# Will this change to a Trainium2 kernel pass its check?

The kernel runs 3 model parts in a row (pythia, phi, minicpm) on the 8 cores of one Trainium2 chip. It is written with Tile and Bass and kept as a source tree under src/, which a build step joins into one file. The check builds it, runs it in the instruction-level simulator with the race detector on, and compares the outputs with a reference. The source before the change passes.

## The change

~~~diff
--- a/src/minicpm/plan.py
+++ b/src/minicpm/plan.py
@@ -65,8 +65,8 @@
     hold(FFN, FFN, psend=[P, CORES, NB], fin=[P, NB]),
     hold(FFN, FFN, precv=[P, CORES, NB], y=[B, D]),
     banks(AHEAD, AHEAD, vectors=5),
-    banks(FRONT, FRONT, w_uk_turned=(5, 7), x_turned=(3, 2), q=(6, 4), rms=7, q_sum=2, latent=3, absorbed=(0, 1), rotated=7),
-    banks(FRONT, FRONT, rope_turned=(5, 4)),
+    banks(FRONT, FRONT, w_uk_turned=(5, 7), x_turned=(3, 2), q=(6, 4), rms=7, q_sum=2, latent=3, absorbed=(1, 4), rotated=7),
+    banks(FRONT, FRONT, rope_turned=(0, 5)),
     banks(TRAVEL, SCORES, early_turned=(6, 0, 1, 5, 3, 4, 2, 6)),
     banks(SCORES, SCORES, lat_turned=(4, 5, 6, 7)),
     banks(SCORES, SCORES, newest=(6, 7), newest_turned=4, newest_scores=4, q_turned=(5, 0, 1)),
--- a/src/minicpm/queries.py
+++ b/src/minicpm/queries.py
@@ -106,6 +106,8 @@
     new_latent_constants(env)
 def run(env, scratch, beside):
     transpose_w_uk(env)
+    for pair in range(2):
+        rot_transposes(env, pair)
     row_squares(env, env.ssum[:], env.x[:], scratch)
     transpose_x(env)
     project(env, range(KT_D))
@@ -116,8 +118,6 @@
     absorb_w_uk(env)
     send_queries(env)
     travelling = env.exchange.mark()
-    for pair in range(2):
-        rot_transposes(env, pair)
     beside()
     for pair in range(2):
         rot_evacuations(env, pair, "va")
~~~

## Review

The diff moves rot_transposes ahead of row_squares in run of src/minicpm/queries.py and changes the PSUM banks of absorbed and rope_turned in plan.py. What do the functions of queries.py read and write, and on which engines?

~~~text
$ cat -n src/minicpm/queries.py | sed -n '1,80p'
1	from src.common.base import ACT, ALU, AX, F32, P
2	from src.common.evacuate import copy, scale
3	from src.common.norm import inverse_root, row_squares
4	from src.common.vectors import row_to_all_by_pe
5	from src.minicpm.config import (
6	    B, BL, C, CORES, D, EPS, H, HE, HL, HQ, KT_D, KV, Q_BANKS, ROT, ROW, ROW_COS, ROW_END, ROW_GC, ROW_SIN, WQ_CHUNKS,
7	)
8	from src.minicpm.exchanges import send_new_latent, send_queries
9	from src.minicpm.keys import new_latent_rows, rot_evacuations, rot_transposes
10	def first_constants(env):
11	    env.dve.memset(env.ones[:], 1.0)
12	    for row in (ROW_COS, ROW_SIN):
13	        copy(env.dve, env.rows[:, row + 16 : row + 32], env.rows[:, row : row + 16])
14	def constants(env):
15	    env.pool.memset(env.qr[:], 0.0)
16	    env.pool.memset(env.qe[:], 0.0)
17	    env.pool.memset(env.cm[:], 1.0)
18	    env.dve.memset(env.mhalf[:], -0.5)
19	    copy(env.dve, env.rep[:].rearrange("p (g b) -> p g b", g=4), env.identf[0:B, 0:B].unsqueeze(1).to_broadcast([B, 4, B]))
20	def _rows_everywhere(env):
21	    return env.vectors[:, 16 : 16 + ROW_END]
22	def rope_constants(env):
23	    dve, ident = env.dve, env.ident
24	    cols = env.vectors = env.bank("vectors", [P, 512])
25	    row_to_all_by_pe(env, _rows_everywhere(env), env.rows[:, 0:ROW_END], env.ones)
26	    for n, row in enumerate((ROW_COS, ROW_SIN)):
27	        env.mm(cols[64:96, n : n + 1], env.rows[:, row : row + 32], env.ones[0:1, 0:1])
28	    dve.tensor_copy(env.cs[64:96, :], cols[64:96, 0:2])
29	    q = slice(64, 96)
30	    cos, sin = env.cs[q, 0:1], env.cs[q, 1:2]
31	    dve.tensor_scalar(env.nsin[q, :], sin, -1.0, None, ALU.mult)
32	    dve.tensor_scalar(env.rope[q, :], ident[q, 64:96], cos, None, ALU.mult)
33	    dve.scalar_tensor_tensor(env.rope[q, 0:16], ident[q, 80:96], env.nsin[q, :], env.rope[q, 0:16], ALU.mult, ALU.add)
34	    dve.scalar_tensor_tensor(env.rope[q, 16:32], ident[q, 64:80], sin, env.rope[q, 16:32], ALU.mult, ALU.add)
35	def new_latent_constants(env):
36	    dve, pool, ident = env.dve, env.pool, env.ident
37	    small = ident[0:B, 0:B].rearrange("p (r i) -> p r i", i=BL)
38	    dve.tensor_reduce(env.mask[:], small, AX.X, ALU.add)
39	    with env.nc.allow_low_precision("sums of one-hot rows are exact"):
40	        dve.tensor_reduce(env.sel4[:], small.rearrange("p r i -> p i r"), AX.X, ALU.add)
41	    pool.tensor_copy(env.sel[:], env.sel4[:].unsqueeze(2).to_broadcast([B, BL, 64]))
42	    rows = _rows_everywhere(env)
43	    cos, sin = rows[0:B, ROW_COS : ROW_COS + ROT], rows[0:B, ROW_SIN : ROW_SIN + ROT]
44	    m7 = env.mask[:, CORES - 1 : CORES]
45	    dve.tensor_scalar(env.m7[:, 0:1], m7, -1.0, None, ALU.mult)
46	    dve.tensor_scalar(env.cm[:, KV - ROT :], cos, -1.0, m7, ALU.add, ALU.mult)
47	    dve.tensor_scalar(env.cm[:, KV - ROT :], env.cm[:, KV - ROT :], 1.0, None, ALU.add)
48	    dve.tensor_scalar(env.sm[:, 0:16], sin[:, 0:16], env.m7[:, 0:1], None, ALU.mult)
49	    dve.tensor_scalar(env.sm[:, 16:32], sin[:, 0:16], m7, None, ALU.mult)
50	    copy(env.act, env.gcb[:], rows[:, ROW_GC : ROW_GC + C])
51	    pool.tensor_copy(env.idp[:], ident[:].rearrange("p (s m) -> p s m", s=2)[:, :, 0:H])
52	def stacked_identities(env):
53	    with env.nc.allow_low_precision("sums of one-hot rows are exact"):
54	        env.dve.tensor_reduce(env.s4[:], env.ident[:].rearrange("p (g b) -> p b g", g=4), AX.X, ALU.add)
55	def transpose_x(env):
56	    for half in range(2):
57	        out = env.whole16("x_turned", half)[:, 0 : 10 * B].rearrange("p (t b) -> p t b", b=B)
58	        tiles = slice(10 * half, 10 * half + 10)
59	        for t in range(10):
60	            env.tr(out[:, t, :], env.x[:, 10 * half + t :: KT_D], env.ident[0:B, 0:B])
61	        gain = env.gat[:, tiles].unsqueeze(2).to_broadcast([P, 10, B])
62	        env.dve.tensor_tensor(env.xt[:, tiles, :], out, gain, ALU.mult)
63	def rms_of_x(env):
64	    squares = env.whole("rms")[:, 0:1]
65	    env.mm(squares, env.rep[:], env.ssum[:], start=True)
66	    inverse_root(env, env.ra[:], squares, D, EPS, env.mhalf)
67	def transpose_w_uk(env):
68	    for c in range(2):
69	        out = env.whole16("w_uk_turned", c)[0:HE, 0 : HL * P].rearrange("e (h p) -> e h p", h=HL)
70	        for h in range(HL):
71	            env.tr(out[:, h, :], env.wuk[:, c, HE * h : HE * h + HE], env.ident[:])
72	        copy(env.act, env.wukt[:, :, c, :].bitcast(F32), out.bitcast(F32))
73	def project(env, tiles):
74	    for t in tiles:
75	        (w, at), rows = env.cut("wq", WQ_CHUNKS, t), slice(32 * (t % 4), 32 * (t % 4) + 32)
76	        for i, (a, b) in enumerate(Q_BANKS):
77	            env.mm(env.whole("q", i)[rows, 0 : b - a], env.xt[:, t, :], w[:, at, a:b], start=t < 4)
78	def partial_sums_to_sbuf(env):
79	    for i, (engine, (a, b)) in enumerate(zip((env.dve, env.act), Q_BANKS)):
80	        copy(engine, env.qpart[:, a:b], env.whole("q", i)[:, 0 : b - a])
~~~

Lines 55 to 80 show transpose_w_uk with an act copy, transpose_x with dve, project into bank tiles q. What order does run give, and what does absorb_w_uk use?

~~~text
$ cat -n src/minicpm/queries.py | sed -n '78,135p'
78	def partial_sums_to_sbuf(env):
79	    for i, (engine, (a, b)) in enumerate(zip((env.dve, env.act), Q_BANKS)):
80	        copy(engine, env.qpart[:, a:b], env.whole("q", i)[:, 0 : b - a])
81	def add_partial_sums(env):
82	    q, down = env.whole("q_sum")[0:HQ, 0 : HL * B], env.whole("latent")[0:B, 0:KV]
83	    for h in range(HL):
84	        env.mm(q[:, B * h : B * h + B], env.qpart[:, HQ * h : HQ * h + HQ], env.s4[:], start=h == 0)
85	    env.mm(down, env.s4[:], env.qpart[:, HL * HQ :], start=True)
86	    copy(env.dve, env.qt[:], q)
87	    env.act.activation(env.kvsend[:], down, ACT.Copy, scale=env.ra[0:B])
88	def absorb_w_uk(env):
89	    dst = env.qsend[:, 0 : HL * ROW].rearrange("b (h c) -> b h c", c=ROW)
90	    where = [(0, 0), (0, 1), (0, 2), (1, 0), (1, 1)]
91	    for h, (bank, g) in enumerate(where):
92	        out = env.whole("absorbed", bank)[32 * g : 32 * g + 32, 0:C]
93	        env.mm(out, env.qt[0:HE, B * h : B * h + B], env.wukt[:, h].rearrange("e k c -> e (k c)"), start=True)
94	    for h in range(HL):
95	        out = env.whole("rotated")[0:B, ROT * h : ROT * h + ROT]
96	        env.mm(out, env.qt[64:96, B * h : B * h + B], env.rope[64:96, :], start=h == 0)
97	    for h, (bank, g) in enumerate(where):
98	        rows = slice(32 * g, 32 * g + 32)
99	        scale(env.dve if bank == 0 else env.act, dst[:, h, 0:C], env.whole("absorbed", bank)[rows, 0:C], env.ra[rows])
100	    turned = env.whole("rotated")[0:B, 0 : HL * ROT].rearrange("b (h r) -> b h r", r=ROT)
101	    scale(env.act, dst[:, :, C:ROW], turned, env.ra[0:B])
102	def ahead(env):
103	    constants(env)
104	    rope_constants(env)
105	    stacked_identities(env)
106	    new_latent_constants(env)
107	def run(env, scratch, beside):
108	    transpose_w_uk(env)
109	    row_squares(env, env.ssum[:], env.x[:], scratch)
110	    transpose_x(env)
111	    project(env, range(KT_D))
112	    partial_sums_to_sbuf(env)
113	    rms_of_x(env)
114	    add_partial_sums(env)
115	    send_new_latent(env)
116	    absorb_w_uk(env)
117	    send_queries(env)
118	    travelling = env.exchange.mark()
119	    for pair in range(2):
120	        rot_transposes(env, pair)
121	    beside()
122	    for pair in range(2):
123	        rot_evacuations(env, pair, "va")
124	    new_latent_rows(env)
125	    return travelling
~~~

The first file shows the callers; the bodies of rot_transposes and rot_evacuations are imported from src/minicpm/keys.py. Which inputs do they read, and which bank tiles do they write?

~~~text
$ cat -n src/minicpm/keys.py | sed -n '1,80p'
1	from src.common.base import ALU, F32, P
2	from src.common.evacuate import copy
3	from src.common.norm import inverse_root, row_squares
4	from src.minicpm.config import B, C, CORES, EPS, KEYS, KV, ROT
5	def rot_transposes(env, pair):
6	    for n in range(8):
7	        slots = env.numbered("rot", pair)[:, 4 * n : 4 * n + 4, :].rearrange("p t r -> p (t r)")
8	        env.tr(env.whole16("rope_turned", pair)[:, P * n : P * n + P], slots, env.ident[:])
9	def rot_evacuations(env, pair, engines):
10	    src = env.whole16("rope_turned", pair).rearrange("p (u n i s) -> p u i n s", u=2, n=4, i=2)
11	    dst = env.rott[:, 8 * pair : 8 * pair + 8, :].rearrange("p (i n) (s u) -> p u i n s", i=2, u=2)
12	    for u in range(2):
13	        copy(env.engine(engines[u]), dst[:, u], src[:, u])
14	def _half(half):
15	    return [4 * n + 2 * half + j for n in range(4) for j in range(2)]
16	def k_turned(env, i):
17	    return env.numbered("kt", i % KEYS)
18	def lat_transposes(env, i, half, banks):
19	    for n, t in enumerate(_half(half)):
20	        words = env.numbered("lat", i)[:, t, :].bitcast(F32)
21	        for g, b in enumerate(banks):
22	            rows = slice(64 * g, 64 * g + 64)
23	            last = env.tr(b[:, 64 * n : 64 * n + 64], words[rows, :], env.identf[rows, rows])
24	    return last
25	def lat_evacuations(env, i, half, engines, banks):
26	    words = k_turned(env, i)[:].rearrange("w t p k -> w t (p k)").bitcast(F32)
27	    dst = words.rearrange("w (n h j) p -> w h n j p", h=2, j=2)[:, half]
28	    return [
29	        copy(env.engine(e), dst[:, :, :, 64 * g : 64 * g + 64], b[:].rearrange("w (n j s) -> w n j s", j=2, s=64))
30	        for g, (e, b) in enumerate(zip(engines, banks))
31	    ]
32	def latents(env, i, half, engines):
33	    banks = env.next_whole("lat_turned", 2)
34	    lat_transposes(env, i, half, banks)
35	    lat_evacuations(env, i, half, engines, banks)
36	def early_latents(env, i):
37	    banks = [env.next_whole("early_turned", 2) for _ in range(2)]
38	    step = lambda half: (
39	        lambda: lat_transposes(env, i, half, banks[half]), lambda: lat_evacuations(env, i, half, "va", banks[half]), [],
40	    )
41	    finished, read = [k_turned(env, i), *banks[0], *banks[1]], [env.numbered("lat", i), env.identf]
42	    env.pipeline.run([step(0), step(1)], 2, [env.dve, env.act], finished, name=f"early_latents{i}", read=read)
43	def new_latent_rows(env):
44	    pool, raw, rope = env.pool, env.kvrecv, KV - ROT
45	    pool.tensor_tensor(env.nrow[:], raw[:], env.cm[:], ALU.mult)
46	    pool.tensor_tensor(env.nturn[:, 0:16], raw[:, rope + 16 : KV], env.sm[:, 0:16], ALU.mult)
47	    pool.tensor_tensor(env.nturn[:, 16:32], raw[:, rope : rope + 16], env.sm[:, 16:32], ALU.mult)
48	    pool.tensor_tensor(env.nrow[:, rope:], env.nrow[:, rope:], env.nturn[:], ALU.add)
49	    spread = [B, CORES, KV]
50	    row, mask = env.nrow[:].unsqueeze(1).to_broadcast(spread), env.mask[:].unsqueeze(2).to_broadcast(spread)
51	    pool.tensor_tensor(env.dexp[:], row, mask, ALU.mult)
52	def new_latent(env):
53	    rows = [env.whole("newest", pair)[:, 0 : C + ROT] for pair in range(2)]
54	    for pair in range(2):
55	        sel = env.sel[:, 2 * pair : 2 * pair + 2, :].rearrange("q s m -> q (s m)")
56	        env.mm(rows[pair], sel, env.dexp[:].rearrange("q r j -> q (r j)"), start=True)
57	    for pair in range(2):
58	        row_squares(env, env.ssq[:, pair : pair + 1], rows[pair][:, 0:C], env.squares[:])
59	    inverse_root(env, env.rst[:], env.ssq[:], C, EPS, env.mhalf)
60	    for pair in range(2):
61	        copy(env.act, env.nlat[:, pair, C:], rows[pair][:, C:])
62	def new_latent_values(env):
63	    for pair in range(2):
64	        row, rms = env.whole("newest", pair)[:, 0:C], env.rst[:, pair : pair + 1]
65	        env.dve.scalar_tensor_tensor(env.nlat[:, pair, 0:C], row, rms, env.gcb[:], ALU.mult, ALU.mult)
66	def new_latent_columns(env):
67	    columns = env.whole("newest_turned")[:, 384:396]
68	    for pair in range(2):
69	        for n, cols in enumerate((slice(0, C, 2), slice(1, C, 2), slice(C + ROT - P, C + ROT))):
70	            out = columns[:, 6 * pair + 2 * n : 6 * pair + 2 * n + 2]
71	            env.mm(out, env.nlat[:, pair, cols], env.ident[:, 0:P:64], start=pair == 0 and n == 0)
72	    copy(env.dve, env.ncol[:].rearrange("p a b -> p (a b)"), columns)
73	def new_scores(env):
74	    out = env.whole("newest_scores")[:]
75	    for s in range(2):
76	        rows = slice(64 * s, 64 * s + 64)
77	        for pair in range(2):
78	            for n in range(2):
79	                col = env.ncol[:, pair, 2 * n + s : 2 * n + s + 1]
80	                env.mm(out[rows, pair : pair + 1], env.qe[:, n, 2 * pair + s, :], col, start=pair == 0 and n == 0)
~~~

The diff edits src/minicpm/plan.py at lines 68 and 69. What other bank entries share banks 0, 1, 4 and 5, and how are phases declared?

~~~text
$ cat -n src/minicpm/plan.py | sed -n '1,80p'
1	from src.common.arena import banks, by_cut, each, hold, stream
2	from src.common.base import F32, P
3	from src.minicpm.config import (
4	    B, BL, C, CORES, D, FL, H, HE, HL, HQ, KEYS, KT_D, KT_F, KV, NB, NL, QW, REM, ROT, ROW, ROW_END, ST,
5	    WD_CHUNKS, WG_CHUNKS, WG_FROM, WQ_CHUNKS,
6	)
7	GIVEN, EARLY, CACHE, AHEAD, FRONT, TRAVEL, SCORES, CONTEXT, MIX, FFN = (
8	    "phi.qk", "phi.v", "phi.down", "phi.last",
9	    "minicpm.queries", "minicpm.travel", "minicpm.scores", "minicpm.context", "minicpm.mix", "minicpm.ffn",
10	)
11	def w_gate_up(n0, n1):
12	    return dict(list(by_cut("wg", WG_CHUNKS, lambda n: [P, 2, n, FL]).items())[n0:n1])
13	def w_down(n0, n1):
14	    return dict(list(by_cut("wd", WD_CHUNKS, lambda n: [P, n, D]).items())[n0:n1])
15	def pairs(**shapes):
16	    return {k: v for name, shape in shapes.items() for k, v in each(name, [shape] * 2).items()}
17	PLAN = [
18	    hold(GIVEN, TRAVEL, late=True, x=[B, D]),
19	    hold(EARLY, MIX, xs=[B, NL]),
20	    stream(GIVEN, FRONT, gat=[P, KT_D], rows=[1, ROW_END]),
21	    stream(GIVEN, FRONT, **by_cut("wq", WQ_CHUNKS, lambda n: [P, n, QW]), wuk=[P, 2, HL * HE]),
22	    stream(EARLY, FRONT, rot0=[P, 32, ROT], rot1=[P, 32, ROT]),
23	    stream(EARLY, CONTEXT, **{f"lat{i}": [P, ST, C] for i in range(2)}),
24	    stream(CACHE, CONTEXT, **{f"lat{i}": [P, ST, C] for i in range(2, BL)}),
25	    stream(CACHE, MIX, wuv=[P, 2, H, HE]),
26	    stream(AHEAD, MIX, **each("wo", [[P, 2, 5, NL]] * 2)),
27	    *(stream(f"minicpm.{stage}", FFN, **w_gate_up(i, i + 1)) for i, stage in enumerate(WG_FROM)),
28	    hold(AHEAD, FRONT, rope=[P, ROT]),
29	    hold(AHEAD, FRONT, F32, cs=[P, 2], nsin=[P, 1], rep=[B, P]),
30	    hold(AHEAD, SCORES, sel4=[B, BL], sel=[B, BL, 64], gcb=[P, C]),
31	    hold(AHEAD, CONTEXT, idp=[P, 2, H]),
32	    hold(AHEAD, SCORES, F32, mask=[B, CORES], cm=[B, KV], sm=[B, ROT], m7=[B, 2]),
33	    hold(CACHE, FFN, ones=[P, P]),
34	    hold(AHEAD, FFN, s4=[P, B]),
35	    hold(GIVEN, FFN, gmt=[P, KT_D]),
36	    hold(AHEAD, FFN, F32, mhalf=[P, BL]),
37	    hold(FRONT, FRONT, wukt=[HE, HL, 2, P], xt=[P, KT_D, B], qpart=[P, QW], qt=[HQ, HL * B]),
38	    hold(FRONT, FRONT, F32, ssum=[B, 1], ra=[P, 1]),
39	    hold(FRONT, SCORES, late=True, qsend=[B, HL * ROW], kvsend=[B, KV]),
40	    hold(AHEAD, SCORES, qe=[P, 2, BL, 64], qr=[P, BL, 64]),
41	    hold(GIVEN, SCORES, qrecv=[B, HL * ROW], kvrecv=[B, KV]),
42	    hold(GIVEN, MIX, mrecv=[P, 640]),
43	    hold(GIVEN, FFN, x2t=[P, KT_D, B]),
44	    hold(FRONT, SCORES, rott=[P, BL * 4, P]),
45	    hold(TRAVEL, SCORES, kt0=[P, ST, P, 2]),
46	    hold(SCORES, SCORES, **{f"kt{i}": [P, ST, P, 2] for i in range(1, KEYS)}),
47	    hold(FRONT, SCORES, dexp=[B, CORES, KV]),
48	    hold(FRONT, SCORES, F32, nrow=[B, KV], nturn=[B, ROT]),
49	    hold(SCORES, SCORES, squares=[P, C], ncol=[P, 2, 6]),
50	    hold(SCORES, SCORES, F32, ssq=[P, 2], rst=[P, 2]),
51	    hold(SCORES, CONTEXT, nlat=[P, 2, C + ROT]),
52	    hold(SCORES, CONTEXT, F32, snew=[P, 2]),
53	    hold(SCORES, CONTEXT, pm=[P, 8, P, 2]),
54	    hold(CONTEXT, CONTEXT, **pairs(ptw=[P, 2, 8, H, 2], dg=[P, 2, H])),
55	    hold(SCORES, CONTEXT, F32, **pairs(mx=[P, 4], m4=[P, 1], nb=[P, 1], sums=[P, 5])),
56	    hold(CONTEXT, CONTEXT, F32, **pairs(total=[P, 1], rs=[P, 1], rsb=[P, 2, H])),
57	    hold(CONTEXT, MIX, ctxt=[P, 2, BL, H]),
58	    hold(MIX, MIX, mixt=[P, 5, 4, B]),
59	    hold(MIX, MIX, late=True, mixrow=[P, 640]),
60	    hold(MIX, FFN, part=[P, NL], x2s=[B, KT_D, B]),
61	    stream(CONTEXT, FFN, **w_down(0, 1)),
62	    stream(MIX, FFN, **w_down(1, len(WD_CHUNKS)), wdr=[REM, D], wdl0=[P, D // 2], wdl1=[P, D // 2]),
63	    hold(FFN, FFN, F32, gz=[P, 224], r2=[P, 1]),
64	    hold(FFN, FFN, h2t=[P, KT_D, B], sq2=[P, KT_D, B], sqs=[P, B], hid=[P, 224], hidt=[P, KT_F, B], hidr=[REM, B]),
65	    hold(FFN, FFN, psend=[P, CORES, NB], fin=[P, NB]),
66	    hold(FFN, FFN, precv=[P, CORES, NB], y=[B, D]),
67	    banks(AHEAD, AHEAD, vectors=5),
68	    banks(FRONT, FRONT, w_uk_turned=(5, 7), x_turned=(3, 2), q=(6, 4), rms=7, q_sum=2, latent=3, absorbed=(0, 1), rotated=7),
69	    banks(FRONT, FRONT, rope_turned=(5, 4)),
70	    banks(TRAVEL, SCORES, early_turned=(6, 0, 1, 5, 3, 4, 2, 6)),
71	    banks(SCORES, SCORES, lat_turned=(4, 5, 6, 7)),
72	    banks(SCORES, SCORES, newest=(6, 7), newest_turned=4, newest_scores=4, q_turned=(5, 0, 1)),
73	    banks(SCORES, CONTEXT, scores0=(0, 1, 2, 3), scores1=(4, 5, 6, 7)),
74	    banks(CONTEXT, CONTEXT, weights0=(0, 1, 2, 3), weights1=(1, 3, 4, 5, 1, 3), context=(0, 2), spread=(2, 6)),
75	    banks(MIX, MIX, mixed=(0, 1, 2), mix_turned=(7, 0, 1, 3, 4), w_o=(2, 6), x2_turned=(3, 4)),
76	    banks(TRAVEL, TRAVEL, first_rows=(7, 4)),
77	    banks(FFN, FFN, last_rows=(2, 7)),
78	    banks(MIX, FFN, gate_up=5, sums=6),
79	    banks(FFN, FFN, squares=7, hid_turned=(0, 1, 3, 4), shares=(2, 7, 0)),
80	]
~~~

The plan puts rope_turned at banks 0 and 5 beside w_uk_turned 0 in bank 5, absorbed 1 beside q 1 in bank 4, and early_turned over banks 6, 0, 1, 5, 3, 4, 2, 6. Possible hazards: bank overlap across the call of beside, PSUM of phi still live in bank 0, and rot0 or rot1 arriving late. The plan read at lines 67 to 79 declares the minicpm banks with phase names. Which functions define banks, whole, whole16, next_whole, numbered?

~~~text
$ grep -rnE 'def (banks|bank|whole|whole16|next_whole|numbered|hold|stream|cut|mark|tr|mm|late)|^    banks\(|banks\(' src
src/pythia/norm.py:33:def transpose_group(env, tiles, k0, k1, bank="turned"):
src/pythia/head.py:37:def late(env):
src/pythia/plan.py:49:    banks(HEAD, ATTENTION, qkv=(0, 1, 2, 3, 4, 5)),
src/pythia/plan.py:50:    banks(HEAD, HEAD, warm=7, gains=6, biases=(2, 3), turned=(4, 5, 6, 7)),
src/pythia/plan.py:51:    banks(ATTENTION, ATTENTION, last_turned=(6, 7)),
src/pythia/plan.py:52:    banks(ATTENTION, UP, scores=2, probs=3, values=7, qk_turned=(0, 1, 5, 6), mix_turned=6, up_bias=6),
src/pythia/plan.py:53:    banks(UP, UP, up=(4, 5, 0, 1)),
src/pythia/plan.py:54:    banks(DOWN, LATE, down=(2, 0, 1, 4)),
src/pythia/plan.py:55:    banks(LATE, LATE, last=(0, 3, 2, 1, 4)),
src/schedule.py:116:    phi_down.run_behind(two, three.ps[phi_plan.BEHIND_BANK], minicpm_mix.two_banks(three, "first_rows"))
src/schedule.py:139:    last_rows = lambda: phi_down.finish_tile(two, 1, minicpm_mix.two_banks(three, "last_rows"), two.act)
src/common/arena.py:42:def hold(first, last, /, dtype=BF16, bufs=1, late=False, loaded=False, **shapes):
src/common/arena.py:44:def stream(first, last, /, **shapes):
src/common/arena.py:46:def banks(first, last, /, **numbers):
src/common/arena.py:86:    def bank(self, name, shape, dtype=F32):
src/common/stream.py:10:def cut_loads(env, name, cuts, pieces, only=None, rows=None):
src/common/exchange.py:52:    def mark(self):
src/common/pe.py:10:def transpose(env, pairs, by_product=False):
src/common/program.py:34:    def numbered(self, name, i):
src/common/program.py:36:    def cut(self, name, cuts, k):
src/common/program.py:39:    def bank(self, name, shape, dtype=F32):
src/common/program.py:43:    def whole(self, name, i=0):
src/common/program.py:45:    def whole16(self, name, i=0):
src/common/program.py:47:    def next_whole(self, name, count):
src/common/program.py:53:    def mm(self, out, lhsT, rhs, start=False):
src/common/program.py:55:    def tr(self, out, in_, ident):
src/common/softmax.py:13:def bank_max(env, out, scores):
src/phi/plan.py:73:    banks(BEFORE, UP, turned=(6, 7)),
src/phi/plan.py:74:    banks(UP, UP, up=(0, 1, 2, 3, 4, 5), spread=7),
src/phi/plan.py:75:    banks(QK, QK, qk=(6, 0)),
src/phi/plan.py:76:    banks(QK, V, qk_turned=(2, 7), scores=(6, 5, 0, 1)),
src/phi/plan.py:77:    banks(V, V, v=(3, 4)),
src/phi/plan.py:78:    banks(DOWN, DOWN, p_turned=(6, 0), mix=(1, 6), mix_turned=(0, 1)),
src/phi/plan.py:79:    banks(DOWN, DOWN, sums0=(7, 2, 5, 3, 4)),
src/phi/plan.py:80:    banks(LAST, LAST, sums1=(0, 6, 1)),
src/phi/attention.py:10:def transpose_qk(env, tt):
src/phi/attention.py:31:def transpose_p(env, pair):
src/minicpm/mix.py:22:def transpose_mix(env):
src/minicpm/mix.py:41:def transpose_x2(env):
src/minicpm/mix.py:51:def two_banks(env, name):
(57 lines in all)
~~~

src/phi/plan.py places sums0 in banks 7, 2, 5, 3, 4 and sums1 in 0, 6, 1, and src/schedule.py line 116 calls phi_down.run_behind. In what order does the schedule call the phi and minicpm parts?

~~~text
$ cat -n src/schedule.py | sed -n '66,145p'
66	    enter("pythia.last")
67	    stream.run("phi_third_loads", phi_loads.v_loads(two, [KS - 1]) + phi_loads.down_loads(two, range(DOWNS[0])))
68	    pythia_down.last_tile_rest(one, lambda: phi_up.ahead(two))
69	def run_phi(program, one, two, three):
70	    enter, exchange, stream = program.arena.enter, program.exchange, program.stream
71	    enter("phi.up")
72	    beside = Beside({12: pythia_down.tail(one, two.x)})
73	    phi_up.run(two, beside)
74	    enter("phi.mid")
75	    phi_up.run_mid(two, beside)
76	    enter("phi.norm")
77	    stream.run("phi_out_loads", phi_loads.out_loads(two))
78	    phi_up.run_norm(two)
79	    enter("phi.qk")
80	    exchange.settle_last()
81	    buffers = phi_exchanges.buffers(two) + minicpm_exchanges.buffers(three)
82	    exchange.open(Block(phi_exchanges.NAMES + minicpm_exchanges.NAMES, buffers, sent=0))
83	    stream.run("minicpm_first_loads", minicpm_loads.first_loads(three))
84	    phi_qkv.run_qk(two)
85	    enter("phi.v")
86	    stream.run("minicpm_early_loads", minicpm_loads.early_loads(three))
87	    phi_qkv.run_v(two)
88	    enter("phi.down")
89	    stream.run("minicpm_cache_loads", minicpm_loads.cache_loads(three))
90	    one.rows[3].store(one, ROW)
91	    stream.run("minicpm_w_uv", minicpm_loads.w_uv(three))
92	    minicpm_queries.first_constants(three)
93	    phi_down.first_tile(two)
94	    enter("phi.last")
95	    stream.run("minicpm_w_o0", minicpm_loads.w_o(three, 0), exchange.mark())
96	    minicpm_queries.ahead(three)
97	    phi_down.run_before(two, lambda rows: hand_to_minicpm(two, three, rows))
98	def hand_to_minicpm(two, three, rows):
99	    arrived = hand_over(two, "next", three.x[:], rows.unsqueeze(1), own=(two.pool, three.xs[:].unsqueeze(1)))
100	    three.stream.run("minicpm_w_o1", minicpm_loads.w_o(three, 1), two.exchange.mark())
101	    two.exchange.store(two.sp, two.rank(two.sp), two.out[0 : three.x.shape[0], :], three.x[:], row=ROW)
102	    return arrived
103	def store_last(two, after):
104	    two.stream.wait(after)
105	    two.rows[1].store(two)
106	def run_minicpm(program, one, two, three):
107	    enter, exchange, stream = program.arena.enter, program.exchange, program.stream
108	    enter("minicpm.queries")
109	    three.by_hand()
110	    gate_up = minicpm_loads.gate_up(three)
111	    stream.run("minicpm_gate_up_load0", gate_up([0]))
112	    scratch = two.recvh[:].rearrange("p r n -> p (r n)")
113	    travelling = minicpm_queries.run(three, scratch, lambda: phi_down.fold_matrices(two))
114	    enter("minicpm.travel")
115	    stream.run("minicpm_gate_up_load1", gate_up([1, 2]), travelling)
116	    phi_down.run_behind(two, three.ps[phi_plan.BEHIND_BANK], minicpm_mix.two_banks(three, "first_rows"))
117	    minicpm_keys.early_latents(three, 0)
118	    enter("minicpm.scores")
119	    stream.run("minicpm_gate_up_load3", gate_up([3]))
120	    minicpm_attention.run_scores(three)
121	    enter("minicpm.context")
122	    stream.run("minicpm_gate_up_load4", gate_up([4]) + minicpm_loads.first_down_loads(three))
123	    minicpm_attention.run_context(three)
124	    enter("minicpm.mix")
125	    def behind_x2():
126	        phi_down.send_second_tile(two)
127	        stream.run("minicpm_last_down_loads", minicpm_loads.last_down_loads(three), exchange.mark())
128	        one.rows[2].store(one, ROW)
129	        two.rows[0].store(two, ROW)
130	    minicpm_mix.run(
131	        three,
132	        lambda: phi_down.run_late(two, three.ps[phi_plan.LATE_BANK]),
133	        lambda: stream.run("minicpm_mix_down_loads", minicpm_loads.mix_down_loads(three), exchange.mark()),
134	        behind_x2,
135	    )
136	    enter("minicpm.ffn")
137	    buffers = phi_exchanges.last_buffers(two) + minicpm_exchanges.last_buffers(three)
138	    exchange.open(Block(phi_exchanges.LAST + minicpm_exchanges.LAST, buffers, sent=0))
139	    last_rows = lambda: phi_down.finish_tile(two, 1, minicpm_mix.two_banks(three, "last_rows"), two.act)
140	    minicpm_ffn.run(three, last_rows, lambda left: store_last(two, left))
~~~

The schedule passes fold_matrices as beside and calls run_behind after it. Banks phi.sums1 take 0, 6 and 1, so bank 0 has a previous owner, and the first rope_turned now follows it. Does down.py keep those sums unread past the hand-over to minicpm?

~~~text
$ cat -n src/phi/down.py | sed -n '32,111p'
32	def first_tile(env):
33	    acc = [env.bank("sums0", [P, CW]) for _ in range(CHUNKS)]
34	    steps = [(j, c) for j in range(JT) for c in range(CHUNKS)]
35	    mlp = Woven([lambda j=j, c=c: hidden_products(env, acc[c][:], 0, c, j, j + 1, first=0) for j, c in steps]).run
36	    mlp(8)
37	    transpose_p(env, 0)
38	    mlp(3)
39	    transpose_p(env, 1)
40	    mlp(4)
41	    mix_values(env, 0)
42	    mlp(2)
43	    mix_values(env, 1)
44	    prepare_residual(env)
45	    preset(env, 0)
46	    mlp(5)
47	    turn_mix(env, 0)
48	    mlp(4)
49	    turn_mix(env, 1)
50	    mlp()
51	    for c0, c1 in SHARED:
52	        rest_products(env, 0, [(acc[c][:], c) for c in range(c0, c1)], start=False)
53	        for c in range(c0, c1):
54	            mix_products(env, acc[c][:], 0, c, stop=True)
55	            take(env, 0, c, acc[c][:])
56	    scatter_head(env, env.numbered("partial", 0))
57	def take(env, tt, c, acc):
58	    out = env.numbered("partial", tt)[:, c * CW : (c + 1) * CW]
59	    return add(env.dve, out, acc, out)
60	def second_tile(env, c0, c1, banks=None):
61	    tt, chunks, (part, _) = 1, range(c0, c1), part_of(c0)
62	    partial, banks = env.numbered("partial", 1), banks or [env.bank("sums1", [P, CW]) for _ in chunks]
63	    def step(n):
64	        c, acc = chunks[n], banks[n][:]
65	        def fill():
66	            if n == 0:
67	                rest_products(env, tt, [(bank[:], c) for bank, c in zip(banks, chunks)], start=True)
68	            mix_products(env, acc, tt, c)
69	            return hidden_products(env, acc, tt, c, 0, JT, last=JT - 1)
70	        return fill, lambda: [take(env, tt, c, acc)], [banks[n]]
71	    steps = [step(n) for n in range(len(chunks))]
72	    read = [env.hid, env.numbered("mixT", tt), *weights(env, part)]
73	    env.pipeline.run(steps, len(steps), [env.dve], [partial], name=f"phi_down_{c0}", read=read)
74	def prepare_residual(env):
75	    for tt in range(TT):
76	        add_to_residual(env, env.total[tt][:], env.xres[:, tt, :], env.bsum[:])
77	def preset(env, tt):
78	    partial = env.numbered("partial", tt)
79	    env.dve.memset(partial[:], 0.0)
80	    copy(env.dve, partial[:, bass.ds(env.rank(env.dve) * NL, NL)], env.numbered("total", tt)[:])
81	def sum_head(env):
82	    sum_cores(env.dve, env.head[:], env.recvh[:], None, env.two[:], env.exchange.arrivals_only)
83	def fold_matrices(env):
84	    for tt, tok in enumerate(TOKS):
85	        select, rows = env.numbered("select", tt), tok * N_CORES
86	        env.dve.memset(select[:], 0.0)
87	        with env.nc.allow_low_precision("sums of one-hot rows are exact"):
88	            same = env.ident[0:rows, 0:rows].rearrange("p (r t) -> p t r", t=tok)
89	            env.dve.tensor_reduce(out=select[0:rows, 0:tok], in_=same, axis=AX.X, op=ALU.add)
90	def finish_tile(env, tt, accs, engine):
91	    rows, mine, at = TOKS[tt] * N_CORES, env.numbered("mine", tt), 0
92	    recv, select = env.recv[0:rows], env.numbered("select", tt)[0:rows]
93	    for acc in accs:
94	        end = at + acc.shape[1]
95	        for g in range(RUNS):
96	            part = recv[:, g * TW + at : g * TW + end]
97	            env.exchange.arrivals_only(env.mm(acc[32 * g : 32 * g + 32, :], select, part, start=True))
98	        copy(engine, mine[:, at:end], acc)
99	        at = end
100	    send_rows(env, tt)
101	def run_before(env, hand_over):
102	    preset(env, 1)
103	    sum_head(env)
104	    arrived = hand_over(env.head[:])
105	    scatter_tokens(env, 0, after=arrived)
106	    for chunks in BEFORE:
107	        second_tile(env, *chunks)
108	def run_behind(env, bank, accs):
109	    second_tile(env, *BEHIND, [bank])
110	    finish_tile(env, 0, accs, env.act)
111	def run_late(env, bank):
~~~

Another hazard is absorbed 1 over q 1 in bank 4. The remainder of arena.py holds bank and every_bank. How are the eight hand tiles made?

~~~text
$ cat -n src/common/arena.py | sed -n '80,130p'
80	            s.tile = self.make(name)
81	        s.check(name, self.stage)
82	        return s.tile
83	    def which(self, name):
84	        self.banks[name].check(name, self.stage)
85	        return self.banks[name]
86	    def bank(self, name, shape, dtype=F32):
87	        offset = self.which(name).next() * BANK
88	        return self.psum.tile(shape, dtype, name=name.replace(".", "_"), offset=offset)
89	    def every_bank(self, name):
90	        return [self.psum.tile([P, BANK // 4], F32, name=f"{name}_bank{n}", offset=n * BANK) for n in range(N_BANKS)]
91	    def finish(self):
92	        idle = [name for name, s in self.slots.items() if not s.made] + [n for n, b in self.banks.items() if not b.taken]
93	        assert not idle, f"nobody asks for {idle}"
94	    def usage(self):
95	        slots = self.slots.values()
96	        needs = [sum(s.size for s in slots if s.first <= i <= s.last) for i in range(len(STAGES))]
97	        return ", ".join(f"{stage} {n}" for stage, n in zip(STAGES, needs))
~~~

early_latents in keys.py passes banks and step functions to pipeline.run. Which waits does the pipeline place before its first write to banks 0 and 5?

~~~text
$ cat -n src/common/pipeline.py | sed -n '1,80p'
1	from src.common.evacuate import copy
2	def copied(env, fill, acc, out, tiles):
3	    return fill, lambda: [copy(env.act, out, acc)], tiles
4	class Pipeline:
5	    def __init__(self, tc):
6	        self.tc = tc
7	        self.full, self.free = tc.alloc_semaphore("pipeline_full"), tc.alloc_semaphore("pipeline_free")
8	    def alone(self, fill, finished, name):
9	        done = {}
10	        with self.tc.tile_critical(name=name, done=done):
11	            fill().then_inc(self.full, 1)
12	            done[(self.full, 1)] = finished
13	    def run(self, steps, banks, engines, finished, name, read=()):
14	        pe, counts, done = self.tc.nc.tensor, [], {}
15	        assert len(engines) == 1 or banks >= len(steps) and not any(tiles for _, _, tiles in steps), name
16	        with self.tc.tile_critical(name=name, done=done):
17	            for n, (fill, drain, tiles) in enumerate(steps):
18	                if n >= banks:
19	                    pe.wait_ge(self.free, counts[n - banks])
20	                fill().then_inc(self.full, 1)
21	                for engine in engines:
22	                    engine.wait_ge(self.full, n + 1)
23	                drained = drain()
24	                for inst in drained:
25	                    inst.then_inc(self.free, 1)
26	                counts.append((counts[-1] if counts else 0) + len(drained))
27	                done[(self.free, counts[-1])] = list(tiles)
28	            done[(self.free, counts[-1])] += finished
29	            done[(self.full, len(steps))] = list(read)
~~~

In pipeline.py the body holds waits on the free and full counts, and tile_critical is given no list of entry waits. Which page or source of the library describes tile_critical and its entry waits?

~~~text
$ grep -rnE 'tile_critical|critical section|entry wait|active_crit' docs
(library or docs, not printed)
~~~

The doc grep pointed to programming-models/02-tile.md lines 118 to 140. Does a section with done wait for earlier readers of its PSUM tiles?

~~~text
$ cat -n docs/trainium-docs/programming-models/02-tile.md | sed -n '112,172p'
(library or docs, not printed)
~~~

Line 153 says that in a section with done= Tile holds each body instruction until prior work on the tensors it touches is done; line 171 counts products of different PE row tiles that land in the same PSUM bank among what Tile does not order, in ordinary code either, and what the kernel orders in the body by a wait or a drain. qt rows 0:HE feed absorbed, rows 64:96 feed rotated. Which HE, B and C does config.py set?

~~~text
$ grep -rnE '^(HE|HL|HQ|B|C|KV|ROT|BL|H|D|Q_BANKS|QW|B,|P)\b|HE|Q_BANKS|ROT =' src/minicpm/config.py
3:B = 32
4:BL = 4
6:D = 2560
8:HL = 5
9:H = 40
10:HQ = 96
11:HE = 64
12:ROT = 32
13:C = 256
15:KV = 36
16:QW = HL * HQ + KV
17:Q_BANKS = ((0, 3 * HQ), (3 * HQ, QW))
~~~

config.py line 11 gives HE = 64, so absorbed uses PE rows 0 to 63 and rotated rows 64 to 95; they write banks 1 and 4 against bank 7, so these two share no bank.

## Verdict

1. The change traces rot_transposes before row_squares and places rope_turned in banks 0 and 5, absorbed in banks 1 and 4. The evacuations stay after beside.
2. Banks 0 and 5 must hold their contents until then. The other FRONT banks in plan.py line 68 are 3, 2, 6, 4, 7, 2, 3, 1, 4, 7, besides w_uk_turned 1 in bank 7 and w_uk_turned 0 in bank 5, which is traced and copied by act earlier. fold_matrices (down.py 83 to 89) uses no PSUM.
3. Bank 4 holds q 1 until act copies it to qpart; absorbed 1 is traced after that copy. Both are accesses to one hand tile (arena.py 89 and 90), outside a critical section.
4. Bank 0 belonged to phi.sums1; its steps (down.py 60 to 73) are traced earlier than the moved transposes and list the bank under the free count.
5. rot0 and rot1 are loaded in phi.v (schedule.py 86), ahead of this code and of x, so no cycle appears.
6. The early_latents call in schedule.py 117 takes banks 6, 0, 1, 5, and first_rows has 7, 4. By line 153 of 02-tile.md, Tile holds each body instruction of a section with done= until prior work on the tensors it touches is done.
7. By line 171 of 02-tile.md, Tile does not order products of different PE row tiles that land in the same PSUM bank. Here absorbed uses rows 0 to 63 in banks 1 and 4, rotated rows 64 to 95 in bank 7, so they share no bank. The kernel likely passes.

Forecast: passes.

## The check

~~~text
tile_stack_pythia_phi_minicpm.py: 51 modules, 3215 lines
Relative error of output 0 in the simulator: 4.098e-03
Relative error of output 1 in the simulator: 6.195e-03
Relative error of output 2 in the simulator: 7.914e-03
1 passed
~~~

## What the pass rests on

The check passed with relative errors 4.098e-03, 6.195e-03 and 7.914e-03. The safety likely rests most on bank 0 staying untouched from rot_transposes to rot_evacuations. How should the kernel fail when absorbed 0 returns to bank 0?

Putting absorbed 0 in bank 1 leaves bank 0 free, so the first rope_turned, traced before row_squares, survives until rot_evacuations. With absorbed 0 back in bank 0, absorb_w_uk writes F32 products over columns 0 to 255 in rows 0 to 95, through the same hand tile and in order, so no race should arise. The later evacuation then reads these F32 halves as BF16 keys. The low halves are arbitrary bits, some likely patterns of NaN or enormous numbers, which enter rott and then the scores of the first two batch entries.

~~~diff
--- a/src/minicpm/plan.py
+++ b/src/minicpm/plan.py
@@ -65,7 +65,7 @@
     hold(FFN, FFN, psend=[P, CORES, NB], fin=[P, NB]),
     hold(FFN, FFN, precv=[P, CORES, NB], y=[B, D]),
     banks(AHEAD, AHEAD, vectors=5),
-    banks(FRONT, FRONT, w_uk_turned=(5, 7), x_turned=(3, 2), q=(6, 4), rms=7, q_sum=2, latent=3, absorbed=(1, 4), rotated=7),
+    banks(FRONT, FRONT, w_uk_turned=(5, 7), x_turned=(3, 2), q=(6, 4), rms=7, q_sum=2, latent=3, absorbed=(0, 4), rotated=7),
     banks(FRONT, FRONT, rope_turned=(0, 5)),
     banks(TRAVEL, SCORES, early_turned=(6, 0, 1, 5, 3, 4, 2, 6)),
     banks(SCORES, SCORES, lat_turned=(4, 5, 6, 7)),
~~~

The build should succeed and no race should be reported. The run should fail on NaN or inf, likely at rot_evacuations or where the scores use rott.

~~~text
tile_stack_pythia_phi_minicpm.py: 51 modules, 3215 lines
E   concourse.bass_interp.WorkerFailure: Worker process crashed during simulation: 1 (exit code 1), 2 (exit code 1), 3 (exit code 1), 4 (exit code 1), 5 (exit code 1), 6 (exit code 1), 7 (exit code 1), 8 (exit code 1)
E   Worker 1 raised bass_rust.NonfiniteError: minicpm_bank0_7207 has 92 nan elements, 0.140380859375%
E   caused by RuntimeError: in instruction I-7361: OpDebugInfo(OpDebugInfoData { op_name: None, tensorizer_id: None, filename: Some("tile_stack_pythia_phi_minicpm.py"), lineno: Some(306), bass_funcname: Some("common_evacuate__copy"), kernel_name: Some("test_tile_stack_pythia_phi_minicpm:timed_kernel"), 
E   (The other workers' errors are in this exception's `raised`, and on stderr.)
1 failed
~~~

## Why

In src/minicpm/plan.py the change gives rope_turned banks 0 and 5 and absorbed banks 1 and 4. In queries.py rot_transposes now precedes absorb_w_uk, while rot_evacuations still follows it, so bank 0 must keep the first pair's transposes across absorb_w_uk. The changed kernel passed. With only absorbed 0 put back in bank 0, all eight workers crashed; worker 1 found 92 nan elements in minicpm_bank0, in copy of evacuate.py. That isolates absorbed 0 in bank 0; the message does not name rot_evacuations, whose use of copy on that bank fits it. No run varies bank 5, bank 4 or the rot loads alone. In these runs, the versions that passed traced no other write to the banks of rope_turned between rot_transposes and rot_evacuations; the version that failed traced the absorbed 0 products there.

Read before the verdict: src/minicpm/queries.py:1-80, src/minicpm/queries.py:78-135, src/minicpm/keys.py:1-80, src/minicpm/plan.py:1-80, src/schedule.py:66-145, src/phi/down.py:32-111, src/common/arena.py:80-130, src/common/pipeline.py:1-80, docs/trainium-docs/programming-models/02-tile.md:112-172.
